# Will this change to a Trainium2 kernel pass its check?

The kernel runs 3 model parts in a row (ditxl, bertb, codegen350) on the 8 cores of one Trainium2 chip. It is written with Tile and Bass and kept as a source tree under src/, which a build step joins into one file. The check builds it, runs it in the instruction-level simulator with the race detector on, and compares the outputs with a reference. The source before the change passes.

## The change

~~~diff
--- a/src/bertb/layer.py
+++ b/src/bertb/layer.py
@@ -4,7 +4,7 @@
 from src.bertb import attn, loads, mlp, proj, qkv
 from src.codegen350 import loads as codegen, prep
 AF = mybir.ActivationFunctionType
-SENDS = 14
+SENDS = 13
 PE = "S0 S1 S2 S3 T0 S4 T1 S5 T2 X0 T3 T4 T5 X1"
 DVE = "S0 S1 S2 T0 S3 T1 S4 T2 S5 T3 X0 T4 T5 X1"
 def run(c):
@@ -15,13 +15,15 @@
     codegen.late(c)
     qkv.pool(c)
     qkv.residual(c)
+    prep.clear(c)
     proj.pool(c)
     mlp.dit_send(c)
-    mlp.pool(c)
+    mlp.rstd_pool(c, 0)
+    mlp.rstd_pool(c, 1)
+    c.pool.wait_ge(c.s.tx, SENDS * c.pool.remote_dma_broadcast_local_sem_inc)
+    mlp.x_send(c)
     prep.turn(c, c.pool, 0, c.s.ct_pool)
     prep.twice(c)
-    c.pool.wait_ge(c.s.tx, SENDS * c.pool.remote_dma_broadcast_local_sem_inc)
-    prep.clear(c)
     qkv.pe(c)
     warm(c, 8, c.a["bw_qkv"][:, 0, 0, 0:512])
     steps(c, PE, {"S": attn.scores_pe, "T": attn.turn_pe, "X": attn.mix_pe})
--- a/src/bertb/mlp.py
+++ b/src/bertb/mlp.py
@@ -60,14 +60,12 @@
     norms.shift_scale(c.nc, a["bxn"][:], a["by"][:], a["bmv"][:, 0:1], a["brstd"][:]).then_inc(s.bd_dve, 1)
     v.wait_ge(s.bd_pe, 2)
     v.tensor_copy(a["bxT3"][:], a.bank16(0)[:, 0 : KT * MY_T]).then_inc(s.bd_dve, 1)
-def pool(c):
-    a, s, g = c.a, c.s, c.pool
-    g.wait_ge(s.bd_dve, 1)
-    norms.rstd(c, a["brstd"][:], a["bmv"][:, 1:2], EPS).then_inc(s.b_pool, 1)
-    g.wait_ge(s.bd_dve, 3)
-    norms.rstd(c, a["brstd"][:], a["bmv"][:, 1:2], EPS).then_inc(s.b_pool, 1)
-    g.wait_ge(s.bd_dve, 5)
-    exchange.gather(c, a["bxT3_all"][:], a["bxT3"][:], s.rx_x3)
+def rstd_pool(c, n):
+    c.pool.wait_ge(c.s.bd_dve, 2 * n + 1)
+    norms.rstd(c, c.a["brstd"][:], c.a["bmv"][:, 1:2], EPS).then_inc(c.s.b_pool, 1)
+def x_send(c):
+    c.pool.wait_ge(c.s.bd_dve, 5)
+    exchange.gather(c, c.a["bxT3_all"][:], c.a["bxT3"][:], c.s.rx_x3)
 def dit_send(c):
     for i in parts("down"):
         c.pool.wait_ge(*landed(c, i))
--- a/src/codegen350/loads.py
+++ b/src/codegen350/loads.py
@@ -1,5 +1,5 @@
 from src.bertb.mlp import y_all
-from src.common.exchange import PER_SHARED
+from src.common.exchange import PER_SEND, PER_SHARED
 from src.common.stream import issue, issue_parts, names
 from src.bertb.loads import AT as EARLY, LOADS as BEFORE
 from src.codegen350.config import B, I, J, PARTS
@@ -29,6 +29,7 @@
     cache(c, "k", a["ck"], x["codegen350_k_past"])
     issue(c, AT["bd"], a["cbd"][:], x["codegen350_b_down"][:].partition_broadcast(B))
 def late(c):
+    c.sp.wait_ge(c.s.rx_x3, PER_SEND)
     issue_parts(c, AT, "down", 2, c.a["cw_down"][:], c.x["codegen350_w_down"][:, :].rearrange("(k p) c -> p k c", p=128))
     for i in (0, 1):
         src = c.x["codegen350_w_o"][:, :].rearrange("(h e) c -> e h c", h=2)
--- a/src/codegen350/plan.py
+++ b/src/codegen350/plan.py
@@ -2,7 +2,10 @@
 from src.common.arena import BF, F32
 PLAN = {
     "r1": [[("ckT", (128, TURNED, 128), BF), ("crot", (128, 4, 32, 16), F32), ("cwq2", (128, 2, KT, 128), BF)]],
-    "r2": [[("ck", (128, I, 2, 256), BF)]],
+    "r2": [[
+        ("ck", (128, I, 2, 256), BF),
+        ("cqb", (128, 2, J, I, 2), BF), ("cprod", (128, J, 2, I), F32), ("cpb", (128, 2, 2, J, GROUPS), BF),
+    ]],
     "r3": [[("cw", (128, 3, KT, 128), BF), ("ccos", (128, 16), BF), ("csin", (128, 16), BF)]],
     "r4": [[("bxT3_stays", (128, 2304), BF), ("crows", (B, 768), BF), ("cbd", (B, D), BF)]],
     "r5": [[("cw_up", (128, KT, 512), BF), ("cw_down", (128, HM, D), BF), ("cw_o", (128, 2, D), BF)]],
@@ -10,9 +13,9 @@
     "act": [[
         ("dy_on_its_way", (128, 1152), BF),
         ("chT", (128, KT, B), BF), 
-        ("cqb", (128, 2, J, I, 2), BF), ("cprod", (128, J, 2, I), F32), ("cs", (128, GROUPS, 4), F32),
+        ("cs", (128, GROUPS, 4), F32),
         ("cnmax", (GROUPS, J), F32), ("cnew", (GROUPS, J), F32), ("csum", (GROUPS, J), F32), ("crinv", (GROUPS, J), F32),
-        ("cp", (GROUPS, 4, J, 32), BF), ("cpb", (128, 2, 2, J, GROUPS), BF), ("cnew_rows", (GROUPS, J, I), F32),
+        ("cp", (GROUPS, 4, J, 32), BF), ("cnew_rows", (GROUPS, J, I), F32),
         ("cnew_v", (128, B), F32), ("cvn", (128, B), F32), ("cmixT", (128, 2, B), BF), ("chidT", (128, HM, B), BF), ("cpart", (B, 8, 128), BF),
         ("crecv", (B, 8, 128), BF), ("cslice", (B, 128), F32), ("call", (B, 8, 128), F32), 
         ("cx", (B, D), F32), ("cy", (B, D), BF),
--- a/src/codegen350/prep.py
+++ b/src/codegen350/prep.py
@@ -28,9 +28,10 @@
             last = c.pool.tensor_copy(c.a["cwq2"][:, h, :, 64 * s : 64 * s + 64], c.a["cw"][:, 0, :, 64 * h : 64 * h + 64])
     last.then_inc(c.s.ct_pool, 1)
 def clear(c):
+    c.pool.wait_ge(c.s.bs_pe, 1)
     for t in ("cqb", "cpb", "cprod"):
         last = c.pool.memset(c.a[t][:], 0.0)
-    last.then_inc(c.s.ct_pool, 1)
+    last.then_inc(c.s.cz_pool, 1)
 def done_with(c, n):
     return (c.s.ck_dve, ON_DVE.index(n) + 1) if n in ON_DVE else (c.s.ck_act, n + 1 - sum(m < n for m in ON_DVE))
 def two(n):
--- a/src/codegen350/qkv.py
+++ b/src/codegen350/qkv.py
@@ -41,7 +41,7 @@
     a, v = c.a, c.dve
     q, kn = heads(a.bank(0)), a.bank(5)[:, 0:B]
     v.wait_ge(c.s.cj_pe, 1)
-    v.wait_ge(c.s.ct_pool, 3)
+    v.wait_ge(c.s.cz_pool, 1)
     for s in (0, 1):
         at = slice(64 * s, 64 * s + 64)
         last = v.tensor_scalar(a["cqb"][at, :, :, :, s], q[at].rearrange("p h (j i) -> p h j i", j=J), SCALE, None, op0=ALU.mult)
~~~

## Review

The change moves the clear of three codegen350 tiles to just behind qkv.residual, ahead of dit_send and x_send, moves the tiles to region r2, and lets the clear increment cz_pool in place of ct_pool. What does the unchanged layer file place ahead and behind on each engine?

~~~text
$ cat -n src/bertb/layer.py | sed -n '1,80p'
1	from concourse import mybir
2	from src.common.blocks import preload, warm
3	from src.common.order import steps
4	from src.bertb import attn, loads, mlp, proj, qkv
5	from src.codegen350 import loads as codegen, prep
6	AF = mybir.ActivationFunctionType
7	SENDS = 14
8	PE = "S0 S1 S2 S3 T0 S4 T1 S5 T2 X0 T3 T4 T5 X1"
9	DVE = "S0 S1 S2 T0 S3 T1 S4 T2 S5 T3 X0 T4 T5 X1"
10	def run(c):
11	    loads.vectors(c)
12	    qkv.values_sp(c)
13	    loads.late(c)
14	    codegen.run(c)
15	    codegen.late(c)
16	    qkv.pool(c)
17	    qkv.residual(c)
18	    proj.pool(c)
19	    mlp.dit_send(c)
20	    mlp.pool(c)
21	    prep.turn(c, c.pool, 0, c.s.ct_pool)
22	    prep.twice(c)
23	    c.pool.wait_ge(c.s.tx, SENDS * c.pool.remote_dma_broadcast_local_sem_inc)
24	    prep.clear(c)
25	    qkv.pe(c)
26	    warm(c, 8, c.a["bw_qkv"][:, 0, 0, 0:512])
27	    steps(c, PE, {"S": attn.scores_pe, "T": attn.turn_pe, "X": attn.mix_pe})
28	    proj.pe(c)
29	    mlp.up_pe(c)
30	    mlp.down_pe(c)
31	    mlp.columns_pe(c)
32	    prep.keys_pe(c, range(prep.FILLS))
33	    preload(c, AF.Exp)
34	    for m in range(6):
35	        attn.exp_act(c, m)
36	    preload(c, AF.Gelu_apprx_tanh)
37	    mlp.up_act(c)
38	    prep.keys_out(c, (0, 1, 2, 3, 4, 5, 6, 8, 10))
39	    qkv.dve(c)
40	    steps(c, DVE, {"S": attn.max_dve, "T": attn.turn_dve, "X": attn.mix_dve})
41	    proj.dve(c)
42	    mlp.up_dve(c)
43	    prep.turn(c, c.dve, 1, c.s.ct_dve)
44	    mlp.dve(c)
45	    prep.keys_out(c, prep.ON_DVE)
~~~

The layer file shows the pool order: qkv.pool, residual, proj.pool, dit_send, then mlp. Where do cz_pool, ct_pool, bs_pe, tx and rx_x3 occur in the whole of src?

~~~text
$ grep -rnE 'cz_pool|ct_pool|bs_pe|s\.tx\b|"tx"|rx_x3|bd_dve|bd_pe' src
src/ditxl/layer.py:38:    c.pool.wait_ge(c.s.tx, SENDS * c.pool.remote_dma_broadcast_local_sem_inc)
src/schedule.py:17:    with section(c, "bertb", late=[(c.s.rx_y, PER_SHARED, "dy_dram"), (c.s.rx_x3, PER_SEND, "bxT3_all")]):
src/common/exchange.py:4:    return c.pool.remote_dma_broadcast_einops(out, src, rx, c.s.tx, **how)
src/bertb/layer.py:21:    prep.turn(c, c.pool, 0, c.s.ct_pool)
src/bertb/layer.py:23:    c.pool.wait_ge(c.s.tx, SENDS * c.pool.remote_dma_broadcast_local_sem_inc)
src/bertb/mlp.py:40:    proj.two_chunks(c, lhsTs, [c.a["bw_down"][:, m, :] for m in range(HM)], OUT).then_inc(c.s.bd_pe, 1)
src/bertb/mlp.py:42:    c.pe.wait_ge(c.s.bd_dve, 4)
src/bertb/mlp.py:44:    transposes(c.nc, c.a.bank16(0)[:, 0 : KT * MY_T], ins, c.a["id_b"]).then_inc(c.s.bd_pe, 1)
src/bertb/mlp.py:47:    v.wait_ge(s.bd_pe, 1)
src/bertb/mlp.py:49:    proj.add_rows(c, OUT, s.bd_dve, 1)
src/bertb/mlp.py:56:    v.scalar_tensor_tensor(a["by"][:], a["bt"][:], a["brstd"][:], a["bbm"][:], op0=ALU.mult, op1=ALU.add).then_inc(s.bd_dve, 1)
src/bertb/mlp.py:58:    norms.stats(c.nc, a["by"][:], 256, a["bst"][:], a["bmv"][:], again=(0,)).then_inc(s.bd_dve, 1)
src/bertb/mlp.py:60:    norms.shift_scale(c.nc, a["bxn"][:], a["by"][:], a["bmv"][:, 0:1], a["brstd"][:]).then_inc(s.bd_dve, 1)
src/bertb/mlp.py:61:    v.wait_ge(s.bd_pe, 2)
src/bertb/mlp.py:62:    v.tensor_copy(a["bxT3"][:], a.bank16(0)[:, 0 : KT * MY_T]).then_inc(s.bd_dve, 1)
src/bertb/mlp.py:65:    g.wait_ge(s.bd_dve, 1)
src/bertb/mlp.py:67:    g.wait_ge(s.bd_dve, 3)
src/bertb/mlp.py:69:    g.wait_ge(s.bd_dve, 5)
src/bertb/mlp.py:70:    exchange.gather(c, a["bxT3_all"][:], a["bxT3"][:], s.rx_x3)
src/bertb/mlp.py:76:    c.pool.wait_ge(c.s.rx_x3, exchange.PER_SEND)
src/bertb/attn.py:17:    last.then_inc(c.s.bs_pe, 1)
src/bertb/attn.py:19:    c.dve.wait_ge(c.s.bs_pe, m + 1)
src/codegen350/layer.py:13:    c.pool.wait_ge(c.s.tx, SENDS * c.pool.remote_dma_broadcast_local_sem_inc)
src/codegen350/loads.py:36:    c.sp.wait_ge(c.s.bd_pe, 1)
src/codegen350/qkv.py:13:    engine.wait_ge(c.s.rx_x3, PER_SEND)
src/codegen350/qkv.py:26:    pe.wait_ge(c.s.ct_pool, 2)
src/codegen350/qkv.py:44:    v.wait_ge(c.s.ct_pool, 3)
src/codegen350/prep.py:29:    last.then_inc(c.s.ct_pool, 1)
src/codegen350/prep.py:33:    last.then_inc(c.s.ct_pool, 1)
~~~

The whole src has no cz_pool; bs_pe is incremented at bertb/attn.py line 17. The placement of the cleared tiles decides the memory question. Where are the regions r1 to r5 and act and the tiles cqb, cprod, cpb named in src?

~~~text
$ grep -rnE '"r[1-5]"|"act"|cqb|cprod|cpb|\bPLAN\b|"ck"' src
src/ditxl/plan.py:3:PLAN = {
src/ditxl/plan.py:4:    "r1": [[("dw_mod", (128, 6 * D), BF), ("dw_mod16", (16, 6 * D), BF)]],
src/ditxl/plan.py:5:    "r2": [[("dx", (128, 6, D), BF), ("dhT", (128, KT, T), BF)]],
src/ditxl/plan.py:6:    "r3": [[("dw_qkv", (128, KT, 3, MY_E), BF)]],
src/ditxl/plan.py:7:    "r4": [[("dw_o", (128, KT, D), BF)], [("drecv", (MY_T, 8, D), BF)]],
src/ditxl/plan.py:8:    "r5": [[("dw_up", (128, KT, HID), BF), ("dw_down", (128, 5, D), BF)]],
src/ditxl/plan.py:15:    "act": [[
src/schedule.py:2:from src.bertb.plan import PLAN as BERTB
src/schedule.py:4:from src.codegen350.plan import PLAN as CODEGEN350
src/schedule.py:10:from src.ditxl.plan import PLAN as DITXL
src/schedule.py:13:    a = Arena(nc, [consts.PLAN, DITXL, BERTB, CODEGEN350])
src/common/arena.py:6:SIZES = {"const": 8192, "r1": 36864, "r2": 27648, "r3": 9216, "r4": 20736, "r5": 21888, "r6": 36864, "act": 30720, "kt": 20480}
src/common/order.py:12:        for n, engine in (("pe", c.pe), ("act", c.act), ("dve", c.dve), ("pool", c.pool)):
src/common/order.py:16:        for n in ("pe", "act", "dve", "pool"):
src/common/consts.py:4:PLAN = {
src/bertb/plan.py:4:PLAN = {
src/bertb/plan.py:5:    "r1": [[("bw_up", (128, KT, HM * 128), BF)]],
src/bertb/plan.py:6:    "r2": [[("bw_qkv", (128, 3, KT, D), BF)]],
src/bertb/plan.py:7:    "r3": [[("bw_o", (128, KT, D), BF)]],
src/bertb/plan.py:8:    "r4": [[("bxT3_all", (128, 8, KT * MY_T), BF)]],
src/bertb/plan.py:14:    "act": [[
src/codegen350/attn.py:21:        last = pe.matmul(scores(c)[:, h, 2 * i + pair], a["ckT"][:, u, :], a["cqb"][:, h, :, i, :], start=True, stop=True)
src/codegen350/attn.py:25:        last = pe.matmul(new(c)[:, j : j + 1], a["cprod"][:, j].rearrange("p h i -> p (h i)"), a["ones_f"][:], start=True, stop=True)
src/codegen350/attn.py:84:            last = pe.matmul(ps[:, g, :], v, a["cpb"][:, pair, :, :, g], start=pair == 0 and g == 0, stop=pair == 1, skip_group_check=True)
src/codegen350/attn.py:89:    out = a["cpb"][:].rearrange("p u s j g -> p (u s) j g")
src/codegen350/plan.py:3:PLAN = {
src/codegen350/plan.py:4:    "r1": [[("ckT", (128, TURNED, 128), BF), ("crot", (128, 4, 32, 16), F32), ("cwq2", (128, 2, KT, 128), BF)]],
src/codegen350/plan.py:5:    "r2": [[("ck", (128, I, 2, 256), BF)]],
src/codegen350/plan.py:6:    "r3": [[("cw", (128, 3, KT, 128), BF), ("ccos", (128, 16), BF), ("csin", (128, 16), BF)]],
src/codegen350/plan.py:7:    "r4": [[("bxT3_stays", (128, 2304), BF), ("crows", (B, 768), BF), ("cbd", (B, D), BF)]],
src/codegen350/plan.py:8:    "r5": [[("cw_up", (128, KT, 512), BF), ("cw_down", (128, HM, D), BF), ("cw_o", (128, 2, D), BF)]],
src/codegen350/plan.py:10:    "act": [[
src/codegen350/plan.py:13:        ("cqb", (128, 2, J, I, 2), BF), ("cprod", (128, J, 2, I), F32), ("cs", (128, GROUPS, 4), F32),
src/codegen350/plan.py:15:        ("cp", (GROUPS, 4, J, 32), BF), ("cpb", (128, 2, 2, J, GROUPS), BF), ("cnew_rows", (GROUPS, J, I), F32),
src/codegen350/loads.py:29:    cache(c, "k", a["ck"], x["codegen350_k_past"])
src/codegen350/qkv.py:47:        last = v.tensor_scalar(a["cqb"][at, :, :, :, s], q[at].rearrange("p h (j i) -> p h j i", j=J), SCALE, None, op0=ALU.mult)
src/codegen350/qkv.py:52:        last = v.tensor_tensor(a["cprod"][at, :, s, :], by_block(kn[at]), a["cqb"][at, s, :, :, s], ALU.mult)
src/codegen350/prep.py:31:    for t in ("cqb", "cpb", "cprod"):
src/codegen350/prep.py:47:        ins = [c.a["ck"][:, i, h, 128 * pair : 128 * pair + 128] for i in two(n) for h in (0, 1) for pair in (0, 1)]
~~~

cqb, cprod and cpb sit in act before the change; r2 holds bw_qkv. How does the arena place tiles, and with which limits?

~~~text
$ cat -n src/common/arena.py | sed -n '1,44p'
1	from concourse import mybir
2	BF, F32 = mybir.dt.bfloat16, mybir.dt.float32
3	SIZE = {BF: 2, F32: 4}
4	BANK = 512
5	FIRST = 16512
6	SIZES = {"const": 8192, "r1": 36864, "r2": 27648, "r3": 9216, "r4": 20736, "r5": 21888, "r6": 36864, "act": 30720, "kt": 20480}
7	REGIONS, _at = {}, FIRST
8	for _name, _bytes in SIZES.items():
9	    REGIONS[_name] = (_at, _bytes)
10	    _at += _bytes
11	class Arena:
12	    def __init__(self, nc, plans):
13	        self.nc, self.where, self.made, self.used = nc, {}, {}, {}
14	        for plan in plans:
15	            for region, tenants in plan.items():
16	                base, size = REGIONS[region]
17	                for tenant in tenants:
18	                    at = 0
19	                    for name, shape, dtype in tenant:
20	                        assert name not in self.where, name
21	                        self.where[name] = (base + at, shape, dtype)
22	                        n = SIZE[dtype]
23	                        for d in shape[1:]:
24	                            n *= d
25	                        at += -(-n // 32) * 32
26	                    assert at <= size, (region, [t[0] for t in tenant], at, size)
27	        slab = nc.alloc_sbuf_tensor("arena", [128, sum(SIZES.values()) // 2], BF)
28	        assert nc.sbuf_base <= FIRST + sum(SIZES.values()) + 32, (nc.sbuf_base, slab)
29	        self.psum = nc.alloc_psum_tensor("psum", [128, 8 * BANK], F32)
30	    def __getitem__(self, name):
31	        if name not in self.made:
32	            offset, shape, dtype = self.where[name]
33	            self.made[name] = self.nc.alloc_sbuf_tensor_at(name, list(shape), dtype, offset=offset)
34	        self.used[name] = self.made[name]
35	        return self.made[name]
36	    def dram(self, name, shape, dtype):
37	        if name not in self.made:
38	            self.made[name] = self.nc.dram_tensor(name, list(shape), dtype, addr_space="Shared")
39	        self.used[name] = self.made[name]
40	        return self.made[name]
41	    def bank(self, i, n=1):
42	        return self.psum[:, i * BANK : (i + n) * BANK]
43	    def bank16(self, i, n=1):
44	        return self.bank(i, n).bitcast(BF)
~~~

The arena places each tenant's tiles in order from the region's base, each rounded up to a multiple of 32 bytes. The grep placed bs_pe and its waits in bertb/attn.py. What stands before the first bs_pe increment?

~~~text
$ cat -n src/bertb/attn.py | sed -n '1,51p'
1	from concourse import mybir
2	from src.common import exchange, softmax
3	from src.common.blocks import transposes
4	from src.bertb.config import E, KT, MY_T
5	ALU = mybir.AluOpType
6	SCORES = (5, 6, 7, 0)
7	def scores_pe(c, m):
8	    if m == 0:
9	        c.pe.wait_ge(c.s.bq_dve, 5)
10	        c.pe.wait_ge(c.s.rx_k, exchange.PER_SEND)
11	    if m >= 4:
12	        c.pe.wait_ge(c.s.bs_exp, m - 3)
13	    keys = c.a["bkT_all"][:].rearrange("p r (m t) -> p r m t", m=KT)
14	    for half in (0, 1):
15	        at = slice(64 * half, 64 * half + 64)
16	        last = c.pe.matmul(c.a.bank(SCORES[m % 4])[at, 0:384], c.a["bqT"][at, m, :], keys[at, :, m, :], start=True, stop=True)
17	    last.then_inc(c.s.bs_pe, 1)
18	def max_dve(c, m):
19	    c.dve.wait_ge(c.s.bs_pe, m + 1)
20	    softmax.minus_max(c.nc, c.a["bnmax"][:, m : m + 1], c.a.bank(SCORES[m % 4])[:, 0:384], mybir.AxisListType.X).then_inc(c.s.bs_max, 1)
21	def exp_act(c, m):
22	    c.act.wait_ge(c.s.bs_max, m + 1)
23	    softmax.exp(c.nc, c.a["bp"][:, m, :], c.a.bank(SCORES[m % 4])[:, 0:384], c.a["bnmax"][:, m : m + 1]).then_inc(c.s.bs_exp, 1)
24	def turn_pe(c, m):
25	    c.pe.wait_ge(c.s.bs_exp, m + 1)
26	    if m >= 2:
27	        c.pe.wait_ge(c.s.bt_ev, m - 1)
28	    p = c.a["bp"][:, m, :]
29	    transposes(c.nc, c.a.bank16(1 + m % 2)[:, 0:384], [p[:, 128 * s : 128 * s + 128] for s in range(3)], c.a["id_b"]).then_inc(c.s.bt_pe, 1)
30	def turn_dve(c, m):
31	    c.dve.wait_ge(c.s.bt_pe, m + 1)
32	    c.dve.tensor_copy(c.a["bpT"][:, m, :], c.a.bank16(1 + m % 2)[:, 0:384]).then_inc(c.s.bt_ev, 1)
33	def mix_bank(c, half):
34	    return c.a.bank(3 + half)[0:MY_T, 0 : 6 * (E + 1)].rearrange("p (h e) -> p h e", h=6)
35	def mix_pe(c, half):
36	    if half == 0:
37	        c.pe.wait_ge(c.s.bv_in, 16)
38	    c.pe.wait_ge(c.s.bt_ev, 3 * half + 3)
39	    for s in range(3):
40	        for i in range(6):
41	            h = 6 * half + i
42	            at = 128 * s + 64 * (h % 2)
43	            last = c.pe.matmul(mix_bank(c, half)[:, i, :], c.a["bpT"][:, h // 2, at : at + MY_T], c.a["bv_all"][:, s, h, :], start=s == 0 and i == 0, stop=s == 2, skip_group_check=True)
44	    last.then_inc(c.s.bm_pe, 1)
45	def mix_dve(c, half):
46	    c.dve.wait_ge(c.s.bm_pe, half + 1)
47	    ps, r = mix_bank(c, half), c.a["brinv"][:, 6 * half : 6 * half + 6]
48	    c.dve.reciprocal(r, ps[:, :, E])
49	    c.dve.drain()
50	    out = c.a["bmix"][:, 384 * half : 384 * half + 384].rearrange("p (h e) -> p h e", h=6)
51	    c.dve.tensor_tensor(out, ps[:, :, 0:E], r.unsqueeze(2).to_broadcast([MY_T, 6, E]), ALU.mult).then_inc(c.s.bm_dve, 1)
~~~

The grep placed bw_qkv in r2 of the bertb plan. What are the other bertb tiles, with their shapes and order?

~~~text
$ cat -n src/bertb/plan.py | sed -n '1,23p'
1	from src.common.arena import BF, F32
2	from src.bertb.config import D, E, HEADS, HM, KT, MY_T
3	VECTORS = ("bbv", "bbo", "bga", "bba", "bbd", "bgm", "bbm")
4	PLAN = {
5	    "r1": [[("bw_up", (128, KT, HM * 128), BF)]],
6	    "r2": [[("bw_qkv", (128, 3, KT, D), BF)]],
7	    "r3": [[("bw_o", (128, KT, D), BF)]],
8	    "r4": [[("bxT3_all", (128, 8, KT * MY_T), BF)]],
9	    "r6": [[("bw_down", (128, HM, D), BF)]],
10	    "kt": [[
11	        ("bkT_all", (128, 8, KT * MY_T), BF), ("bv_all", (128, 3, HEADS, E + 1), BF),
12	        ("bp", (128, 6, 384), BF), ("bpT", (128, 6, 384), BF), ("bmix", (MY_T, D), BF),
13	    ]],
14	    "act": [[
15	        ("dy_stays", (128, 1152), BF),
16	        ("bxT", (128, KT * MY_T), BF), ("bqT", (128, KT, 64), BF), ("bkT", (128, KT * MY_T), BF), ("bv", (MY_T, HEADS, E + 1), BF),
17	        ("bnmax", (128, 6), F32), ("brinv", (MY_T, HEADS), F32), ("bmixT", (128, KT * MY_T), BF),
18	        ("bx1", (MY_T, D), F32), ("bt", (MY_T, D), F32), ("bxn", (MY_T, D), BF), ("bx1T", (128, KT * MY_T), BF), ("bhidT", (128, HM * MY_T), BF),
19	        ("bst", (MY_T, 24), F32), ("bmv", (MY_T, 2), F32), ("brstd", (MY_T, 1), F32),
20	        *((n, (MY_T, D), BF) for n in VECTORS),
21	        ("by", (MY_T, D), BF), ("bxT3", (128, KT * MY_T), BF),
22	    ]],
23	}
~~~

The layer file showed qkv.pool and qkv.residual ahead on pool and qkv.pe on pe. What does each wait for, and who reads bw_qkv?

~~~text
$ cat -n src/bertb/qkv.py | sed -n '1,74p'
1	from concourse import mybir
2	from src.common import exchange
3	from src.common.arena import BF
4	from src.common.blocks import by_tiles, transposes
5	from src.common.stream import landed
6	from src.bertb.config import CHUNK, COL_K, COL_Q, D, E, HEADS, KT, MY_T, SCALE
7	from src.bertb.loads import AT, parts
8	ALU = mybir.AluOpType
9	def columns(c, first, n):
10	    return c.a["cols"][:, first : first + n].unsqueeze(2).to_broadcast([128, n, MY_T])
11	def tiles(ap):
12	    return ap.rearrange("p (m t) -> p m t", t=MY_T)
13	def v_all(c):
14	    return c.a.dram("bv_dram", (8 * MY_T, HEADS * (E + 1)), BF)
15	def pe(c):
16	    a, s, pe = c.a, c.s, c.pe
17	    x = a["dy"][0:MY_T, 0:D]
18	    for half in (0, 1):
19	        pe.wait_ge(s.f_dve, 2 + half)
20	        ps = a.bank16(0)[:, 3 * MY_T * half : 3 * MY_T * half + 3 * MY_T]
21	        last = transposes(c.nc, ps, [x[:, 128 * k : 128 * k + 128] for k in range(3 * half, 3 * half + 3)], a["id_b"])
22	    last.then_inc(s.bq_pe, 1)
23	    xT = [a["bxT"][:, MY_T * k : MY_T * k + MY_T] for k in range(KT)]
24	    w = a["bw_qkv"]
25	    def turned(which, bank):
26	        outs = [a.bank(bank)[:, MY_T * m : MY_T * m + MY_T] for m in range(KT)]
27	        by_tiles(c.nc, outs, lambda m, k: w[:, which, k, 128 * m : 128 * m + 128], lambda m, k: xT[k], KT).then_inc(s.bq_pe, 1)
28	    for i in parts("k"):
29	        pe.wait_ge(*landed(c, i))
30	    pe.wait_ge(s.bq_dve, 1)
31	    turned(1, 1)
32	    for i in parts("v"):
33	        pe.wait_ge(*landed(c, i))
34	    for n in (0, 1):
35	        for k in range(KT):
36	            last = pe.matmul(a.bank(3 + n)[0:MY_T, 0:CHUNK], xT[k], w[:, 2, k, CHUNK * n : CHUNK * n + CHUNK], start=k == 0, stop=k == KT - 1)
37	        last.then_inc(s.bq_pe, 1)
38	    for i in parts("q"):
39	        pe.wait_ge(*landed(c, i))
40	    turned(0, 2)
41	def dve(c):
42	    a, s, v = c.a, c.s, c.dve
43	    v.wait_ge(s.bq_pe, 1)
44	    v.tensor_copy(a["bxT"][:], a.bank16(0)[:, 0 : KT * MY_T]).then_inc(s.bq_dve, 1)
45	    v.wait_ge(s.bq_pe, 2)
46	    v.tensor_tensor(tiles(a["bkT"][:]), tiles(a.bank(1)[:, 0 : KT * MY_T]), columns(c, COL_K, KT), ALU.add).then_inc(s.bq_dve, 1)
47	    v.wait_ge(*landed(c, AT["bbv"]))
48	    for n in (0, 1):
49	        v.wait_ge(s.bq_pe, 3 + n)
50	        at = slice(CHUNK * n, CHUNK * n + CHUNK)
51	        ps, bias = (t.rearrange("p (h e) -> p h e", e=E) for t in (a.bank(3 + n)[0:MY_T, 0:CHUNK], a["bbv"][:, at]))
52	        v.tensor_tensor(a["bv"][:, 6 * n : 6 * n + 6, 0:E], ps, bias, ALU.add).then_inc(s.bq_dve, 1)
53	    v.wait_ge(s.bq_pe, 5)
54	    v.wait_ge(s.b_pool, 1)
55	    v.scalar_tensor_tensor(a["bqT"][:, :, 0:MY_T], tiles(a.bank(2)[:, 0 : KT * MY_T]), SCALE, columns(c, COL_Q, KT), op0=ALU.mult, op1=ALU.add).then_inc(s.bq_dve, 1)
56	def pool(c):
57	    a, s, g = c.a, c.s, c.pool
58	    g.memset(a["bqT"][:], 0.0)
59	    g.memset(a["bv"][:, :, E : E + 1], 1.0).then_inc(s.b_pool, 1)
60	    g.wait_ge(s.bq_dve, 2)
61	    exchange.gather(c, a["bkT_all"][:], a["bkT"][:], s.rx_k)
62	    g.wait_ge(s.bq_dve, 4)
63	    g.wait_ge(s.b_pool, 1)
64	    exchange.gather_rows(c, v_all(c)[:, :], a["bv"][:].rearrange("p h e -> p (h e)"), s.rx_v)
65	def residual(c):
66	    a, g, s = c.a, c.pool, c.s
67	    for n in ("bbo", "bga", "bba", "bbd"):
68	        g.wait_ge(*landed(c, AT[n]))
69	    g.tensor_tensor(a["bt"][:], a["bba"][:], a["bbd"][:], ALU.add)
70	    g.tensor_tensor(a["bx1"][:], a["dy"][0:MY_T, 0:D], a["bbo"][:], ALU.add).then_inc(s.b_pool, 1)
71	def values_sp(c):
72	    c.sp.wait_ge(c.s.rx_k, exchange.PER_SEND)
73	    c.sp.wait_ge(c.s.rx_v, exchange.PER_SHARED)
74	    c.sp.dma_start(out=c.a["bv_all"][:], in_=v_all(c)[:, :].rearrange("(s p) (h e) -> p s h e", p=128, h=HEADS)).then_inc(c.s.bv_in, 16)
~~~

The grep showed the bd_dve and bd_pe chain in mlp.py.

~~~text
$ cat -n src/bertb/mlp.py | sed -n '1,79p'
1	from concourse import mybir
2	from src.common import exchange, norms
3	from src.common.arena import BF
4	from src.common.blocks import by_tiles, transposes
5	from src.common.stream import landed
6	from src.bertb import proj
7	from src.bertb.config import D, EPS, HM, KT, MY_T, T
8	from src.bertb.loads import AT, parts
9	from src.ditxl import mlp as ditxl
10	from src.ditxl.loads import AT as DIT
11	ALU, AF = mybir.AluOpType, mybir.ActivationFunctionType
12	WIDE = 8 * MY_T
13	OUT = ((6, slice(0, MY_T)), (7, slice(64, 64 + MY_T)))
14	def hidden(m):
15	    return slice(512 * (m // 4) + m % 4, 512 * (m // 4) + 512, 4)
16	def up_pe(c):
17	    for i in parts("up"):
18	        c.pe.wait_ge(*landed(c, i))
19	    c.pe.wait_ge(c.s.bp_dve, 5)
20	    for i in range(3):
21	        outs = [c.a.bank(3 + i)[:, MY_T * m : MY_T * m + MY_T] for m in range(8)]
22	        w = lambda m, k: c.a["bw_up"][:, k, hidden(8 * i + m)]
23	        by_tiles(c.nc, outs, w, lambda m, k: c.a["bx1T"][:, MY_T * k : MY_T * k + MY_T], KT).then_inc(c.s.bu_pe, 1)
24	def up_dve(c):
25	    c.dve.wait_ge(*landed(c, DIT["bup"]))
26	    for i in range(3):
27	        c.dve.wait_ge(c.s.bu_pe, i + 1)
28	        bias = c.a["bup_cols"][:, 8 * i : 8 * i + 8].unsqueeze(2).to_broadcast([128, 8, MY_T])
29	        ps = c.a.bank(3 + i)[:, 0:WIDE]
30	        c.dve.tensor_tensor(ps.rearrange("p (m t) -> p m t", m=8), ps.rearrange("p (m t) -> p m t", m=8), bias, ALU.add).then_inc(c.s.bu_dve, 1)
31	def up_act(c):
32	    for i in range(3):
33	        c.act.wait_ge(c.s.bu_dve, i + 1)
34	        c.act.activation(c.a["bhidT"][:, WIDE * i : WIDE * i + WIDE], c.a.bank(3 + i)[:, 0:WIDE], AF.Gelu_apprx_tanh).then_inc(c.s.bu_act, 1)
35	def down_pe(c):
36	    for i in parts("down"):
37	        c.pe.wait_ge(*landed(c, i))
38	    c.pe.wait_ge(c.s.bu_act, 3)
39	    lhsTs = [c.a["bhidT"][:, MY_T * m : MY_T * m + MY_T] for m in range(HM)]
40	    proj.two_chunks(c, lhsTs, [c.a["bw_down"][:, m, :] for m in range(HM)], OUT).then_inc(c.s.bd_pe, 1)
41	def columns_pe(c):
42	    c.pe.wait_ge(c.s.bd_dve, 4)
43	    ins = [c.a["bxn"][:, 128 * k : 128 * k + 128] for k in range(KT)]
44	    transposes(c.nc, c.a.bank16(0)[:, 0 : KT * MY_T], ins, c.a["id_b"]).then_inc(c.s.bd_pe, 1)
45	def dve(c):
46	    a, s, v = c.a, c.s, c.dve
47	    v.wait_ge(s.bd_pe, 1)
48	    v.wait_ge(s.b_pool, 4)
49	    proj.add_rows(c, OUT, s.bd_dve, 1)
50	    for n in ("bgm", "bbm"):
51	        v.wait_ge(*landed(c, AT[n]))
52	    v.drain()
53	    v.scalar_tensor_tensor(a["bt"][:], a["bx1"][:], a["bmv"][:, 0:1], a["bgm"][:], op0=ALU.subtract, op1=ALU.mult)
54	    v.wait_ge(s.b_pool, 5)
55	    v.drain()
56	    v.scalar_tensor_tensor(a["by"][:], a["bt"][:], a["brstd"][:], a["bbm"][:], op0=ALU.mult, op1=ALU.add).then_inc(s.bd_dve, 1)
57	    v.drain()
58	    norms.stats(c.nc, a["by"][:], 256, a["bst"][:], a["bmv"][:], again=(0,)).then_inc(s.bd_dve, 1)
59	    v.wait_ge(s.b_pool, 6)
60	    norms.shift_scale(c.nc, a["bxn"][:], a["by"][:], a["bmv"][:, 0:1], a["brstd"][:]).then_inc(s.bd_dve, 1)
61	    v.wait_ge(s.bd_pe, 2)
62	    v.tensor_copy(a["bxT3"][:], a.bank16(0)[:, 0 : KT * MY_T]).then_inc(s.bd_dve, 1)
63	def pool(c):
64	    a, s, g = c.a, c.s, c.pool
65	    g.wait_ge(s.bd_dve, 1)
66	    norms.rstd(c, a["brstd"][:], a["bmv"][:, 1:2], EPS).then_inc(s.b_pool, 1)
67	    g.wait_ge(s.bd_dve, 3)
68	    norms.rstd(c, a["brstd"][:], a["bmv"][:, 1:2], EPS).then_inc(s.b_pool, 1)
69	    g.wait_ge(s.bd_dve, 5)
70	    exchange.gather(c, a["bxT3_all"][:], a["bxT3"][:], s.rx_x3)
71	def dit_send(c):
72	    for i in parts("down"):
73	        c.pool.wait_ge(*landed(c, i))
74	    ditxl.y_send(c)
75	def y_send(c):
76	    c.pool.wait_ge(c.s.rx_x3, exchange.PER_SEND)
77	    exchange.gather_rows(c, y_all(c)[:, :], c.a["by"][:], c.s.rx_y1)
78	def y_all(c):
79	    return c.a.dram("by_dram", (T, D), BF)
~~~

The grep showed a ck load and an sp wait on bd_pe in codegen350/loads.py. What stands on the sp queue, and what comes behind the new wait on rx_x3?

~~~text
$ cat -n src/codegen350/loads.py | sed -n '1,40p'
1	from src.bertb.mlp import y_all
2	from src.common.exchange import PER_SHARED
3	from src.common.stream import issue, issue_parts, names
4	from src.bertb.loads import AT as EARLY, LOADS as BEFORE
5	from src.codegen350.config import B, I, J, PARTS
6	def blocks(name):
7	    return [f"{name}{part}{j}" for part in range(PARTS) for j in range(J)]
8	NAMES = ["cos", "sin", "wq", "wk", "wv", *blocks("k"), "bd", *names("down", 2), "o0", "o1", *blocks("v")]
9	AT = {n: BEFORE + i for i, n in enumerate(NAMES)}
10	LOADS = BEFORE + len(NAMES)
11	def cache(c, name, out, past):
12	    n = I // PARTS
13	    for part in range(PARTS):
14	        for j in range(J):
15	            first = I * j + n * part
16	            src = past[first : first + n].rearrange("b h (p s) e -> p (b h) (s e)", s=4)
17	            dst = out[32 * j : 32 * j + 32, n * part : n * part + n].rearrange("p i h f -> p (i h) f")
18	            issue(c, AT[f"{name}{part}{j}"], dst, src)
19	def early_up(c):
20	    c.sp.wait_ge(c.s.u_pe, 10)
21	    issue_parts(c, EARLY, "next_up", 2, c.a["cw_up"][:], c.x["codegen350_w_up"][:, :].rearrange("(k p) c -> p k c", p=128))
22	def run(c):
23	    a, x, s = c.a, c.x, c.s
24	    c.sp.wait_ge(s.bp_pe, 3)
25	    for n in ("cos", "sin"):
26	        issue(c, AT[n], a[f"c{n}"][:], x[f"codegen350_{n}"][0, :].partition_broadcast(128))
27	    for i, n in enumerate("qkv"):
28	        issue(c, AT[f"w{n}"], a["cw"][:, i, :, :], x[f"codegen350_w_{n}"][:, :].rearrange("(k p) c -> p k c", p=128))
29	    cache(c, "k", a["ck"], x["codegen350_k_past"])
30	    issue(c, AT["bd"], a["cbd"][:], x["codegen350_b_down"][:].partition_broadcast(B))
31	def late(c):
32	    issue_parts(c, AT, "down", 2, c.a["cw_down"][:], c.x["codegen350_w_down"][:, :].rearrange("(k p) c -> p k c", p=128))
33	    for i in (0, 1):
34	        src = c.x["codegen350_w_o"][:, :].rearrange("(h e) c -> e h c", h=2)
35	        issue(c, AT[f"o{i}"], c.a["cw_o"][64 * i : 64 * i + 64, :, :], src)
36	    c.sp.wait_ge(c.s.bd_pe, 1)
37	    cache(c, "v", c.a["cv"], c.x["codegen350_v_past"])
38	def rows(c):
39	    c.sp.wait_ge(c.s.rx_y1, PER_SHARED)
40	    c.sp.dma_start(out=c.a["crows"][:], in_=y_all(c)[288:384, :]).then_inc(c.s.cx_in, 16)
~~~

The grep showed the waits on ct_pool 2 and 3 in codegen350/qkv.py. Which accesses stand behind them?

~~~text
$ cat -n src/codegen350/qkv.py | sed -n '1,56p'
1	from concourse import mybir
2	from src.common.exchange import PER_SEND
3	from src.common.stream import landed
4	from src.codegen350.config import B, COL_B, COL_G, HALF, J, KT, SCALE, XT
5	from src.codegen350.loads import AT
6	ALU, AF = mybir.AluOpType, mybir.ActivationFunctionType
7	def heads(ps):
8	    return ps[:, 0 : 2 * B].rearrange("p (h b) -> p h b", h=2)
9	def by_block(ap):
10	    return ap.rearrange("p (j i) -> p j i", j=J)
11	def rows(c, ks, on_act):
12	    engine = c.act if on_act else c.dve
13	    engine.wait_ge(c.s.rx_x3, PER_SEND)
14	    for k in ks:
15	        at = HALF * (k % XT)
16	        g, b = (c.a["cols"][:, col + k : col + k + 1] for col in (COL_G, COL_B))
17	        out, src = c.a["chT"][:, k, :].rearrange("p (r t) -> p r t", r=2), c.a["bxT3_all"][:, 6:8, at : at + HALF]
18	        if on_act:
19	            last = c.act.activation(out, src, AF.Identity, bias=b, scale=g)
20	        else:
21	            last = c.dve.tensor_scalar(out, src, g, b, op0=ALU.mult, op1=ALU.add)
22	    last.then_inc(c.s.cj_act if on_act else c.s.cj_dve, 1)
23	def pe(c):
24	    a, pe = c.a, c.pe
25	    pe.wait_ge(*landed(c, AT["wv"]))
26	    pe.wait_ge(c.s.ct_pool, 2)
27	    pe.wait_ge(c.s.ct_dve, 1)
28	    pe.wait_ge(c.s.cj_dve, 1)
29	    pe.wait_ge(c.s.cj_act, 1)
30	    q, kn, vn = heads(a.bank(0)), a.bank(5)[:, 0:B], a.bank(6)[:, 0:B]
31	    for k in range(KT):
32	        for out, w, opens in (
33	            (q[:, 0, :], a["cwq2"][:, 0, k, :], True),
34	            (kn, a["cw"][:, 1, k, :], True),
35	            (q[:, 1, :], a["cwq2"][:, 1, k, :], False),
36	            (vn, a["cw"][:, 2, k, :], True),
37	        ):
38	            last = pe.matmul(out, w, a["chT"][:, k, :], start=opens and k == 0, stop=k == KT - 1, skip_group_check=True)
39	    last.then_inc(c.s.cj_pe, 1)
40	def dve(c):
41	    a, v = c.a, c.dve
42	    q, kn = heads(a.bank(0)), a.bank(5)[:, 0:B]
43	    v.wait_ge(c.s.cj_pe, 1)
44	    v.wait_ge(c.s.ct_pool, 3)
45	    for s in (0, 1):
46	        at = slice(64 * s, 64 * s + 64)
47	        last = v.tensor_scalar(a["cqb"][at, :, :, :, s], q[at].rearrange("p h (j i) -> p h j i", j=J), SCALE, None, op0=ALU.mult)
48	    last.then_inc(c.s.cj_dve, 1)
49	    v.drain()
50	    for s in (0, 1):
51	        at = slice(64 * s, 64 * s + 64)
52	        last = v.tensor_tensor(a["cprod"][at, :, s, :], by_block(kn[at]), a["cqb"][at, s, :, :, s], ALU.mult)
53	    last.then_inc(c.s.cj_dve, 1)
54	def act(c):
55	    c.act.wait_ge(c.s.cj_pe, 1)
56	    c.act.copy(c.a["cvn"][:], c.a.bank(6)[:, 0:B]).then_inc(c.s.cj_act, 1)
~~~

New hazards are the r2 tail under bw_qkv, the bxT3 source of a send still in flight, and the sp queue. The grep showed only some lines of the act region of the codegen350 plan. What is its full act list, and which tiles come after the moved ones?

~~~text
$ cat -n src/codegen350/plan.py | sed -n '1,20p'
1	from src.codegen350.config import B, D, GROUPS, HM, I, J, KT, TURNED
2	from src.common.arena import BF, F32
3	PLAN = {
4	    "r1": [[("ckT", (128, TURNED, 128), BF), ("crot", (128, 4, 32, 16), F32), ("cwq2", (128, 2, KT, 128), BF)]],
5	    "r2": [[("ck", (128, I, 2, 256), BF)]],
6	    "r3": [[("cw", (128, 3, KT, 128), BF), ("ccos", (128, 16), BF), ("csin", (128, 16), BF)]],
7	    "r4": [[("bxT3_stays", (128, 2304), BF), ("crows", (B, 768), BF), ("cbd", (B, D), BF)]],
8	    "r5": [[("cw_up", (128, KT, 512), BF), ("cw_down", (128, HM, D), BF), ("cw_o", (128, 2, D), BF)]],
9	    "r6": [[("cv", (128, I, 2, 256), BF)]],
10	    "act": [[
11	        ("dy_on_its_way", (128, 1152), BF),
12	        ("chT", (128, KT, B), BF), 
13	        ("cqb", (128, 2, J, I, 2), BF), ("cprod", (128, J, 2, I), F32), ("cs", (128, GROUPS, 4), F32),
14	        ("cnmax", (GROUPS, J), F32), ("cnew", (GROUPS, J), F32), ("csum", (GROUPS, J), F32), ("crinv", (GROUPS, J), F32),
15	        ("cp", (GROUPS, 4, J, 32), BF), ("cpb", (128, 2, 2, J, GROUPS), BF), ("cnew_rows", (GROUPS, J, I), F32),
16	        ("cnew_v", (128, B), F32), ("cvn", (128, B), F32), ("cmixT", (128, 2, B), BF), ("chidT", (128, HM, B), BF), ("cpart", (B, 8, 128), BF),
17	        ("crecv", (B, 8, 128), BF), ("cslice", (B, 128), F32), ("call", (B, 8, 128), F32), 
18	        ("cx", (B, D), F32), ("cy", (B, D), BF),
19	    ]],
20	}
~~~

Shapes in the codegen350 plan use names from its config file. What are B, I, J, GROUPS, TURNED, HM and KT, some of which set the size of the r2 tail?

~~~text
$ cat -n src/codegen350/config.py | sed -n '1,25p'
1	B, D, HEADS, E = 96, 1024, 16, 64
2	HALF = 48
3	J, I = 4, 24
4	PARTS = 4
5	PAST = 128
6	SCALE = 0.125
7	EPS = 1e-5
8	KT = D // 128
9	XT = 6
10	HM = 4
11	GROUPS = 2 * I
12	TURNED = 2 * GROUPS
13	COL_G, COL_B, COL_UP = 87, 95, 103
14	CORES = ("core_a", "core_b", "hbm")
15	SHARD = {
16	    "codegen350_w_q": (None, CORES),
17	    "codegen350_w_k": (None, CORES),
18	    "codegen350_w_v": (None, CORES),
19	    "codegen350_k_past": (None, CORES, None, None),
20	    "codegen350_v_past": (None, CORES, None, None),
21	    "codegen350_w_o": (CORES, None),
22	    "codegen350_w_up": (None, CORES),
23	    "codegen350_b_up": (CORES,),
24	    "codegen350_w_down": (CORES, None),
25	}
~~~

GROUPS is 48 and I is 24, so ck takes 24576 bytes and cqb 768, cprod 768, cpb 1536: the sum is 27648, exactly the r2 size. Does the changed kernel build, run without a race and match the reference?

## Verdict

1. cqb, cprod and cpb move behind ck in r2: 24576 + 768 + 768 + 1536 = 27648 bytes, the exact region size, so it fits. The ck load does not reach them.
2. The clear now runs before the tx wait. The tail lies under bw_qkv. scores_pe increments bs_pe after the v and q matmuls on the same engine, which had waited for the weight loads; the warm of layer.py line 26 is earlier too. bs_pe 1 covers these. It needs rx_k and bq_dve 5: no cycle.
3. ct_pool keeps turn and twice, so the wait for 2 still fits. cz_pool 1 orders the clear before cqb and cprod.
4. tx is awaited for 13 before x_send, and again in codegen350. x_send may still read bxT3 (29472 to 30048 in act), but codegen350's act now ends at 22912: no overwrite.
5. sp waits for rx_x3 after the k and bd loads. x_send needs nothing issued behind that wait: no deadlock.
6. Step 2 weighs most and is ordered.

Forecast: passes.

## The check

~~~text
tile_stack_ditxl_bertb_codegen350.py: 37 modules, 1687 lines
Relative error of output 0 in the simulator: 2.482e-03
Relative error of output 1 in the simulator: 4.500e-03
Relative error of output 2 in the simulator: 6.053e-03
1 passed
~~~

## What the pass rests on

The check passed on all three outputs. One point was too narrow: bytes from 24576 lie in the third matrix of bw_qkv, read by the v matmuls, and bertb/qkv.py line 62 already makes pool wait for bq_dve 4, behind bq_pe 4. What happens when both bs_pe and that place in the pool order are taken away?

The clear writes the last 3072 bytes of r2, which are part of the v weights in bw_qkv. Two orders keep it behind the v matmuls: the wait for bs_pe 1 in clear, and the place of clear behind qkv.pool, whose wait for bq_dve 4 follows bq_pe 4. With the wait gone and clear ahead of qkv.pool, nothing in the section orders pool's memset with the load of the v weights or with the matmuls that read them, so the memset should conflict with one of the two.

~~~diff
--- a/src/bertb/layer.py
+++ b/src/bertb/layer.py
@@ -13,9 +13,9 @@
     loads.late(c)
     codegen.run(c)
     codegen.late(c)
+    prep.clear(c)
     qkv.pool(c)
     qkv.residual(c)
-    prep.clear(c)
     proj.pool(c)
     mlp.dit_send(c)
     mlp.rstd_pool(c, 0)
--- a/src/codegen350/prep.py
+++ b/src/codegen350/prep.py
@@ -28,7 +28,6 @@
             last = c.pool.tensor_copy(c.a["cwq2"][:, h, :, 64 * s : 64 * s + 64], c.a["cw"][:, 0, :, 64 * h : 64 * h + 64])
     last.then_inc(c.s.ct_pool, 1)
 def clear(c):
-    c.pool.wait_ge(c.s.bs_pe, 1)
     for t in ("cqb", "cpb", "cprod"):
         last = c.pool.memset(c.a[t][:], 0.0)
     last.then_inc(c.s.cz_pool, 1)
~~~

The run should fail on the tail of r2: likely a RaceCondition between the pool memset of cqb, cpb or cprod and the v weights of bw_qkv, or a conflicting-read message for bw_qkv.

~~~text
tile_stack_ditxl_bertb_codegen350.py: 37 modules, 1686 lines
E   concourse.bass_interp.WorkerRaceCondition: Worker process crashed during simulation: 1 (exit code 1), 2 (exit code 1), 3 (exit code 1), 5 (exit code 1), 6 (exit code 1), 7 (exit code 1), 8 (exit code 1)
E   Worker 1 raised bass_rust.RaceCondition: Single-core race (core 0)
E   WRITE(timed_kernel/cqb_1793) without proper synchronization with prior op WRITE(timed_kernel/bw_qkv_189) that updates k_load5 to 48, but this WRITE only waited on k_load5 >= 32. The prior op is SDMA packets on HWDGE queue of SP (qSPDynamicHW) engines 0,1,2,3,4,5,6,7,8,9,10,11,12,13,14,15 (#53 on engine 0).
E   Prior Instruction I-201 :  SP DMACopy wait:S[k_load5]>=32 out=[dt.bfloat16@timed_kernel/bw_qkv_189_set+11520:[[13824, 128], [768, 3], [1, 768]]] in=[dt.bfloat16@bertb_w_v_set+294912:[[768, 128], [98304, 3], [1, 768]]] queue=qSPDynamicHW mode=Copy oob_is_err=True cce_op=AluOpType.bypass single_packet=False ant_dge_precooked=True  update:S[k_load5]+=16 layer=timed_kernel
E   Current Instruction I-1794 :  PL Memset wait:S[k_end_ditxl_pe]>=1 out=[dt.bfloat16@timed_kernel/cqb_1793_set:[[384, 128], [1, 384]]] mode=Const constant=0  layer=timed_kernel
E   Prior WRITE AP: PhysicalAccessPattern(ap=[[13824, 128], [768, 3], [1, 768]], offset=11520, dtype=dt.bfloat16, dynamic_ap_info=None, memref='timed_kernel/bw_qkv_189', memsetref='timed_kernel/bw_qkv_189_set', shape_register=None, bass_ap=None)
E   Current WRITE AP: PhysicalAccessPattern(ap=[[384, 128], [1, 384]], offset=0, dtype=dt.bfloat16, dynamic_ap_info=None, memref='timed_kernel/cqb_1793', memsetref='timed_kernel/cqb_1793_set', shape_register=None, bass_ap=None)
E   Shadow view of prior WRITE:1171
E   Shadow view of current WRITE:376
E   Prior Instruction Traceback:
E     File "test_sim_stack_ditxl_bertb_codegen350.py", line 1161, in test_tile_stack_ditxl_bertb_codegen350
E       _rtest()
E     File "test_sim_stack_ditxl_bertb_codegen350.py", line 867, in test_tile_stack_ditxl_bertb_codegen350
E       _ret = tile_stack_ditxl_bertb_codegen350_kernel(tc, ins, outs)
E     File "src/main.py:7, in tile_stack_ditxl_bertb_codegen350_kernel
E       schedule__program(tc, ins, outs)
E     File "src/schedule.py:16, in schedule__program
E       ditxl_layer__run(c)
E     File "src/ditxl/layer.py:16, in ditxl_layer__run
E       bertb_loads__early(c)
E     File "src/bertb/loads.py:18, in bertb_loads__early
E       common_stream__issue_parts(c, bertb_loads__AT, n, bertb_loads__PARTS[n], c.a["bw_qkv"][:, i, :, :], w[n])
E     File "src/common/stream.py:14, in common_stream__issue_parts
E       common_stream__issue(c, at[part], out[:, cols], src[:, cols])
E     File "src/common/stream.py:7, in common_stream__issue
E       c.sp.dma_start(out=out, in_=src).then_inc(c.ring[i % r], 16)
E   Current Instruction Traceback:
E     File "test_sim_stack_ditxl_bertb_codegen350.py", line 1161, in test_tile_stack_ditxl_bertb_codegen350
E       _rtest()
E     File "test_sim_stack_ditxl_bertb_codegen350.py", line 867, in test_tile_stack_ditxl_bertb_codegen350
E       _ret = tile_stack_ditxl_bertb_codegen350_kernel(tc, ins, outs)
E     File "src/main.py:7, in tile_stack_ditxl_bertb_codegen350_kernel
E       schedule__program(tc, ins, outs)
E     File "src/schedule.py:18, in schedule__program
E       bertb_layer__run(c)
E     File "src/bertb/layer.py:16, in bertb_layer__run
E       codegen350_prep__clear(c)
E     File "src/codegen350/prep.py:32, in codegen350_prep__clear
E       last = c.pool.memset(c.a[t][:], 0.0)
E   caused by RuntimeError: in instruction I-1794: OpDebugInfo(OpDebugInfoData { op_name: None, tensorizer_id: None, filename: Some("tile_stack_ditxl_bertb_codegen350.py"), lineno: Some(826), bass_funcname: Some("codegen350_prep__clear"), kernel_name: Some("test_tile_stack_ditxl_bertb_codegen350:timed_kernel"), 
E   (The other workers' errors are in this exception's `raised`, and on stderr.)
1 failed
~~~

## Why

The tiles cqb, cprod and cpb now occupy the last 3072 bytes of r2, over v weights in bw_qkv. In the version that passed, clear in src/codegen350/prep.py waits for bs_pe 1 and stands behind qkv.pool, whose wait for bq_dve 4 follows the v matmuls; these wait for the v loads. The broken run removed both orders, and worker 1 raised a RaceCondition: the memset of cqb against a load of v weights. It does not tell whether either order suffices alone, nor does it test tx, rx_x3 or the smaller act list.

The clear stood behind qkv.pool's waits on the pool queue in the source before the change and in the version that passed; placed ahead of them, without the bs_pe wait and with its tiles in r2, it raced.

Read before the verdict: src/bertb/layer.py:1-80, src/common/arena.py:1-44, src/bertb/attn.py:1-51, src/bertb/plan.py:1-23, src/bertb/qkv.py:1-74, src/bertb/mlp.py:1-79, src/codegen350/loads.py:1-40, src/codegen350/qkv.py:1-56, src/codegen350/plan.py:1-20, src/codegen350/config.py:1-25.
